# Will this change to a Trainium2 kernel pass its check?

The kernel runs 3 model parts in a row (tinyllama, hgrn, minicpm2) on the 8 cores of one Trainium2 chip. It is written with Tile and Bass and kept as a source tree under src/, which a build step joins into one file. The check builds it, runs it in the instruction-level simulator with the race detector on, and compares the outputs with a reference. The source before the change passes.

## The change

~~~diff
--- a/src/common/arena.py
+++ b/src/common/arena.py
@@ -3,6 +3,7 @@
 F32, BF16 = mybir.dt.float32, mybir.dt.bfloat16
 EPS = 1e-6
 RA, RB, RC, RD = (24576 * i for i in range(4))
+RAT, RBT, RDT = RA + 23040, RB + 23040, RD + 15360
 RXS, RX = 4, 6144
 RX0 = 4 * 24576
 TXR = RX0 + RXS * RX
@@ -12,28 +13,31 @@
 W0 = Y0 + 12288
 E0 = W0 + 16896
 C0 = E0 + 8448
-BYTES = C0 + 12928
+Z0 = C0 + 12928
+BYTES = Z0 + 1280
+HT, WT = H0 + 12288, W0 + 13824
 TABLE = {
     "rx": (RX0, [128, RXS, 3072], BF16),
     "txr": (TXR, [128, 4608], BF16),
     "t_qkv": (RA, [128, 16, 384], BF16),
-    "t_kv": (RD, [128, 2, 16, 64], BF16),
     "t_o": (RA + 12288, [128, 16, 256], BF16),
     "t_gate": (RB, [128, 16, 704], BF16),
     "t_up": (RC, [128, 16, 704], BF16),
+    "t_kv": (RD, [128, 2, 16, 64], BF16),
     "t_down": (RD, [128, 6, 2048], BF16),
-    "h_yuf": (RB, [128, 3, 12, 192], BF16),
-    "h_o": (RB + 13824, [96, 2, 1536], BF16),
-    "h_gate": (RC, [128, 12, 512], BF16),
-    "h_up": (RC + 12288, [128, 12, 512], BF16),
-    "h_down": (RD, [128, 4, 1536], BF16),
-    "m_kraw": (RA, [128, 5, 24, 64], BF16),
-    "m_qkv": (RA + 15360, [128, 12, 320], BF16),
-    "m_up": (RA, [128, 12, 480], BF16),
-    "m_v": (RB, [128, 5, 24, 64], BF16),
-    "m_o": (RB + 15360, [64, 3, 1536], BF16),
-    "m_gate": (RD + 12288, [128, 12, 480], BF16),
-    "m_down": (RC, [128, 4, 1536], BF16),
+    "h_yuf": (RA, [128, 3, 12, 192], BF16),
+    "h_o": (RA + 13824, [96, 2, 1536], BF16),
+    "h_gate": (H0, [128, 12, 512], BF16),
+    "h_up": (Y0, [128, 12, 512], BF16),
+    "h_down": (X0, [128, 4, 1536], BF16),
+    "m_kraw": (RB, [128, 24, 5, 64], BF16),
+    "m_qkv": (RB + 15360, [128, 12, 320], BF16),
+    "kT": (RC, [128, 12, 640], BF16),
+    "m_o": (RC + 15360, [64, 3, 1536], BF16),
+    "m_v": (RD, [128, 24, 5, 64], BF16),
+    "m_gate": (RA, [128, 12, 480], BF16),
+    "m_up": (RA + 11520, [128, 12, 480], BF16),
+    "m_down": (RB, [128, 4, 1536], BF16),
     "xt": (X0, [128, 3, 2048], BF16),
     "hT": (H0, [128, 16, 384], BF16),
     "junk": (Y0, [128, 2048], BF16),
@@ -52,7 +56,7 @@
     "tu": (W0 + 12288, [128, 2, 192], F32),
     "x1": (W0 + 13824, [128, 2, 384], F32),
     "rxa": (W0 + 3072, [128, 2304], BF16),
-    "hx": (Y0, [128, 2, 12, 192], BF16),
+    "hx": (RDT, [128, 2, 12, 192], BF16),
     "zf": (W0, [96, 2, 192], F32),
     "tf": (W0 + 1536, [96, 2, 192], F32),
     "keep": (W0 + 3072, [96, 2, 192], F32),
@@ -60,7 +64,7 @@
     "trail": (W0 + 6144, [96, 2, 2, 192], F32),
     "zy": (W0 + 9216, [96, 2, 192], F32),
     "ty": (W0 + 10752, [96, 2, 192], F32),
-    "ts": (Y0 + 9216, [96, 2, 2, 192], BF16),
+    "ts": (RAT, [96, 2, 2, 192], BF16),
     "raw2": (E0, [128, 2, 3, 96], BF16),
     "own2": (E0 + 1152, [128, 2, 3, 96], F32),
     "own2g": (E0 + 3456, [128, 2, 3, 96], F32),
@@ -93,36 +97,35 @@
     "rb": (C0 + 9824, [128, 2, 192], F32),
     "sq": (C0 + 11360, [128, 384], BF16),
     "diag": (C0 + 12128, [96, 2, 96], F32),
-    "xr": (X0, [128, 8, 72], F32),
-    "x3": (X0 + 2304, [128, 288], BF16),
-    "h3": (X0 + 2880, [128, 288], BF16),
-    "x4": (X0 + 3456, [128, 288], F32),
-    "qkv3": (X0 + 4608, [24, 5, 64], F32),
-    "new3": (X0 + 5888, [24, 5, 64], BF16),
-    "rope3": (X0 + 6528, [24, 4, 128], F32),
-    "qblk": (X0 + 8576, [128, 940], BF16),
-    "p3": (X0 + 10464, [72, 641], BF16),
-    "tg3": (Y0, [128, 96], F32),
-    "th3": (Y0 + 384, [128, 96], F32),
-    "tw3": (Y0 + 768, [128, 96], F32),
-    "tu3": (Y0 + 1152, [128, 96], F32),
-    "hid3": (Y0 + 1536, [128, 4, 24], BF16),
-    "tx3": (Y0 + 1728, [128, 2, 288], BF16),
-    "pT3": (Y0 + 2880, [128, 5, 72], BF16),
-    "pick": (Y0 + 3616, [24, 72], BF16),
-    "vexp": (Y0 + 3776, [72, 128], BF16),
-    "diag3": (Y0 + 4032, [72, 72], BF16),
-    "mixT": (Y0 + 4192, [64, 3, 24], BF16),
-    "knew": (Y0 + 4352, [128, 12], BF16),
-    "trig3": (Y0 + 4384, [24, 2, 32], BF16),
-    "top3": (Y0 + 4512, [72, 3], F32),
-    "r3": (Y0 + 4544, [24, 4], F32),
-    "diag24": (Y0 + 4576, [24, 24], F32),
-    "rb24": (Y0 + 4672, [128, 2, 24], F32),
-    "sq3": (Y0 + 4864, [128, 288], BF16),
-    "y2": (Y0 + 5440, [128, 288], BF16),
-    "rows2": (Y0 + 6016, [24, 1536], BF16),
-    "kT": (H0, [128, 12, 640], BF16),
+    "xr": (RDT, [128, 8, 72], F32),
+    "x3": (RDT + 2304, [128, 288], BF16),
+    "h3": (RDT + 2880, [128, 288], BF16),
+    "x4": (RDT + 3456, [128, 288], F32),
+    "qkv3": (RDT + 4608, [24, 5, 64], F32),
+    "rows2": (RDT + 4608, [24, 1536], BF16),
+    "new3": (RDT + 5888, [24, 5, 64], BF16),
+    "rope3": (RDT + 6560, [24, 4, 128], F32),
+    "qblk": (WT, [128, 940], BF16),
+    "pT3": (WT + 1888, [128, 5, 72], BF16),
+    "mixT": (WT + 2624, [64, 3, 24], BF16),
+    "pick": (WT + 2784, [24, 72], BF16),
+    "p3": (HT, [72, 641], BF16),
+    "tg3": (HT + 1312, [128, 96], F32),
+    "th3": (HT + 1696, [128, 96], F32),
+    "tw3": (HT + 2080, [128, 96], F32),
+    "tu3": (HT + 2464, [128, 96], F32),
+    "hid3": (HT + 2848, [128, 4, 24], BF16),
+    "tx3": (RBT, [128, 2, 288], BF16),
+    "vexp": (RBT + 1152, [72, 128], BF16),
+    "sq3": (Z0, [128, 288], BF16),
+    "y2": (Z0, [128, 288], BF16),
+    "diag3": (Z0 + 576, [72, 72], BF16),
+    "knew": (Z0 + 736, [128, 12], BF16),
+    "trig3": (Z0 + 768, [24, 2, 32], BF16),
+    "top3": (Z0 + 896, [72, 3], F32),
+    "r3": (Z0 + 928, [24, 4], F32),
+    "diag24": (Z0 + 960, [24, 24], F32),
+    "rb24": (Z0 + 1056, [128, 2, 24], F32),
 }
 def open_all(nc, base, psum):
     m = SimpleNamespace(ps=psum)
--- a/src/common/consts.py
+++ b/src/common/consts.py
@@ -32,15 +32,17 @@
     pool.wait_ge(k.s.vz, 3)
     for h in range(2):
         pool.tensor_tensor(out=m.parity[:, h : h + 1], in0=m.diag[0:8, h, 0:1], in1=m.diag[0:8, h, 1:2], op=ALU.add).then_inc(cst, 1)
-def vectors(k, nd):
+def first(k):
     nc, m, s = k.nc, k.m, k.s
-    nc.scalar.dma_start(out=m.g0[:], in_=k.ins["tinyllama_g_a"][:].rearrange("(p k) -> p k", p=128)).then_inc(s.vin, 16)
+    nc.scalar.dma_start(out=m.g0[:], in_=k.ins["tinyllama_g_a"][:].rearrange("(p k) -> p k", p=128)).then_inc(s.g0, 16)
     nc.scalar.wait_ge(s.vz, 1)
     for key, (row, rows) in VEC.items():
         v = k.ins[key]
         nc.scalar.dma_start(out=m.vraw[row : row + rows, 0 : v.shape[0] // rows], in_=v[:].rearrange("(r n) -> r n", r=rows)).then_inc(s.vin, 16)
-    nc.tensor.wait_ge(s.cst, READY)
-    nc.tensor.wait_ge(s.vin, 16 * (len(VEC) + 1))
+def vectors(k, nd):
+    nc, m, s = k.nc, k.m, k.s
+    nc.tensor.wait_ge(s.vin, 16 * len(VEC))
+    nc.tensor.wait_ge(s.eD, nd - 2)
     pt = bank(m, nd % 3, BF16)[:, 0:64]
     nc.tensor.transpose(pt, m.vraw[:], m.ident[0:64, 0:64]).then_inc(s.fD, 1)
     nc.vector.wait_ge(s.fD, nd + 1)
--- a/src/common/ffn.py
+++ b/src/common/ffn.py
@@ -11,11 +11,13 @@
     nc, m, s = k.nc, k.m, k.s
     tok = rb[0].shape[1]
     def step(q):
-        (*weights, n), (j, i) = pairs[q // 2], divmod(q, 2)
+        (*weights, n, loaded), (j, i) = pairs[q // 2], divmod(q, 2)
         u, w = u0 + j, (u0 + j) % 2
         def fill(t):
             for wait in ready if q == 0 else ():
                 nc.tensor.wait_ge(*wait)
+            if i == 0 and loaded:
+                nc.tensor.wait_ge(*loaded)
             nc.tensor.wait_ge(s.eD, t - 2)
             for b in range(nb):
                 op = nc.tensor.matmul(bank(m, t % 3)[0:n, 0:tok], weights[i](b), x(b), start=b == 0, stop=b == nb - 1)
--- a/src/common/sems.py
+++ b/src/common/sems.py
@@ -1,9 +1,9 @@
 from types import SimpleNamespace
 from src.common.arena import RXS
-LDS = 16
+LDS = 18
 NAMES = (
     *("fD", "eD", "fA", "eA"),
-    *("cst", "vz", "vin", "cred"),
+    *("cst", "vz", "vin", "g0", "cred"),
     *("trig", "own", "kv", "sq", "ms", "rstd", "rope", "mx", "rcp", "nm", "pv", "mixed"),
     *("pay", "sqd", "powd", "dgd", "th", "tw", "hid"),
     *("hx", "tf", "rec", "ts", "ownd"),
--- a/src/common/stream.py
+++ b/src/common/stream.py
@@ -1,4 +1,4 @@
-DMAS = (4, 4, 4, 4, 4, 5, 4, 4, 4, 4, 4, 4, 5, 4, 4, 4)
+DMAS = (4, 4, 4, 4, 4, 4, 4, 4, 4, 4, 4, 4, 4, 4, 4, 4, 4, 4)
 def fetch(k, n, parts, *after):
     sp = k.nc.sync
     assert len(parts) == DMAS[n]
--- a/src/hgrn/feed.py
+++ b/src/hgrn/feed.py
@@ -3,9 +3,9 @@
 def hidden(k, c, u, piece, rb):
     m, s = k.m, k.s
     rx = exchange.view(k, piece, 288)
-    pairs = [(*[lambda b, t=t, j=j: t[:, b, 128 * j : 128 * j + 128] for t in (m.h_gate, m.h_up)], 128) for j in range(STEPS)]
+    pairs = [(*[lambda b, t=t, j=j: t[:, b, 128 * j : 128 * j + 128] for t in (m.h_gate, m.h_up)], 128, None) for j in range(STEPS)]
     hid = lambda j: m.hid[:, j, 192 * c : 192 * c + 192]
-    ready = [exchange.arrived(k, piece), stream.loaded(k, 9)]
+    ready = [exchange.arrived(k, piece), stream.loaded(k, 8), stream.loaded(k, 9)]
     return ffn.hidden(k, u, pairs, lambda b: block(rx, b), NB, (m.rb[:, c], lambda: (s.eA, rb())), hid, ready)
 def down(k, c, nd, na, u, sent, turns=TURNS):
     m, s = k.m, k.s
@@ -18,7 +18,7 @@
     rx = exchange.view(k, piece, 288)
     x = lambda b: rx[:, 2 * (b // 3) + 1, 96 * (b % 3) + 72 : 96 * (b % 3) + 96]
     gate, up = (lambda b, j, t=t: t[:, b, 128 * j : 128 * j + 128] for t in (m.h_gate, m.h_up))
-    nd = ffn.thin(k, nd, 0, NB, x, gate, up, (m.rb[:, 1, 168:192], (s.eA, rb)), [exchange.arrived(k, piece), stream.loaded(k, 9)])
+    nd = ffn.thin(k, nd, 0, NB, x, gate, up, (m.rb[:, 1, 168:192], (s.eA, rb)), [exchange.arrived(k, piece), stream.loaded(k, 8), stream.loaded(k, 9)])
     weights = lambda i, b: m.h_down[:, i, 128 * b : 128 * b + 128]
     return ffn.thin_sums(k, nd, STEPS, lambda i: m.hid3[:, i, :], weights, m.tx3[:, 0], [(s.tn, 3), stream.loaded(k, 10)])
 
--- a/src/hgrn/gates.py
+++ b/src/hgrn/gates.py
@@ -23,7 +23,7 @@
     def fill(q, w):
         def write(t):
             if q == 0:
-                nc.tensor.wait_ge(*stream.loaded(k, 7))
+                nc.tensor.wait_ge(*stream.loaded(k, 6))
             nc.tensor.wait_ge(s.eD, t - 2)
             for i in range(2):
                 for b in range(NB):
--- a/src/hgrn/mix.py
+++ b/src/hgrn/mix.py
@@ -4,6 +4,6 @@
     m, s = k.m, k.s
     weights = lambda i, b: m.h_o[:, i, 128 * b : 128 * b + 128]
     parts = m.txr[:, 2304 * c : 2304 * c + 2304]
-    ready = [(s.ts, c + 1), stream.loaded(k, 8)]
+    ready = [(s.ts, c + 1), stream.loaded(k, 7)]
     return ffn.down(k, nd, na, TURNS, 2, lambda i: m.ts[:, c, i, :], weights, lambda p: unit_place(parts, p), ready, sent)
 
--- a/src/hgrn/plan.py
+++ b/src/hgrn/plan.py
@@ -5,17 +5,18 @@
     m, ins = k.m, k.ins
     w = [blocks(ins[f"hgrn_w_{x}"], 0, 12) for x in "yuf"]
     parts = [(m.h_yuf[:, 2], w[2]), (m.h_yuf[:, 1], w[1]), *halves(m.h_yuf[:, 0], ins["hgrn_w_y"], 12)]
-    stream.fetch(k, 7, parts, *after)
+    stream.fetch(k, 6, parts, *after)
 def o(k):
     w = k.ins["hgrn_w_o"]
-    stream.fetch(k, 8, [(k.m.h_o[:, i, 768 * h : 768 * h + 768], w[96 * i : 96 * i + 96, 768 * h : 768 * h + 768]) for i in range(2) for h in range(2)])
-def gate_up(k):
-    stream.fetch(k, 9, halves(k.m.h_gate, k.ins["hgrn_w_mgate"], 12) + halves(k.m.h_up, k.ins["hgrn_w_mup"], 12))
+    stream.fetch(k, 7, [(k.m.h_o[:, i, 768 * h : 768 * h + 768], w[96 * i : 96 * i + 96, 768 * h : 768 * h + 768]) for i in range(2) for h in range(2)])
+def gate_up(k, *after):
+    stream.fetch(k, 8, stream.quarters(k.m.h_gate, k.ins["hgrn_w_mgate"], 12), *after)
+    stream.fetch(k, 9, stream.quarters(k.m.h_up, k.ins["hgrn_w_mup"], 12))
 def down(k, *after):
     stream.fetch(k, 10, stream.quarters(k.m.h_down, k.ins["hgrn_w_mdown"], 4), *after)
 def own(k, c, rx, arrived):
-    sp = k.nc.sync
-    sp.wait_ge(*arrived)
-    src = rx.rearrange("p s (j t) -> p (s j) t", j=2)[:, bass.ds((k.pid // 2) * 3, 3), bass.ds((k.pid % 2) * 96, 96)]
-    sp.dma_start(out=k.m.raw2[:, c], in_=src).then_inc(k.s.raw[c], 16)
+    q, pid = k.nc.scalar, k.pid_act
+    q.wait_ge(*arrived)
+    src = rx.rearrange("p s (j t) -> p (s j) t", j=2)[:, bass.ds((pid // 2) * 3, 3), bass.ds((pid % 2) * 96, 96)]
+    q.dma_start(out=k.m.raw2[:, c], in_=src).then_inc(k.s.raw[c], 16)
 
--- a/src/main.py
+++ b/src/main.py
@@ -10,7 +10,7 @@
     return {**t_config.SHARDS, **h_config.SHARDS, **m_config.SHARDS}
 def tile_stack_tinyllama_hgrn_minicpm2_kernel(tc, ins, outs):
     nc = tc.nc
-    k = SimpleNamespace(nc=nc, tc=tc, ins=ins, pid=nc.sync.partition_id(), s=sems.open_all(tc))
+    k = SimpleNamespace(nc=nc, tc=tc, ins=ins, pid=nc.sync.partition_id(), pid_act=nc.scalar.partition_id(), s=sems.open_all(tc))
     y0d = [nc.dram_tensor(f"y0d{c}", [8, 96, 512], BF16) for c in range(2)]
     y1d = [nc.dram_tensor(f"y1d{c}", [8, 96, 384], BF16) for c in range(2)]
     base = (nc.sbuf_base + 31) // 32 * 32
--- a/src/minicpm2/attend.py
+++ b/src/minicpm2/attend.py
@@ -46,13 +46,14 @@
     nc.tensor.wait_ge(s.m3, 5)
     nc.tensor.wait_ge(s.eD, nd)
     nc.tensor.wait_ge(s.eA, expanded)
-    nc.tensor.wait_ge(*stream.loaded(k, 12))
+    nc.tensor.wait_ge(*stream.loaded(k, 13))
     nc.tensor.matmul(ps, m.vexp[:], m.diag3[:], start=True, stop=False, skip_group_check=True)
     for j in range(PAIRS):
         for i in range(BLK):
-            last = j == PAIRS - 1 and i == BLK - 1
-            w = m.m_v[:, i, 2 * j : 2 * j + 2, :].rearrange("p b e -> p (b e)")
-            op = nc.tensor.matmul(ps[:, 6 * j : 6 * j + 6], w, m.pT3[:, i, 6 * j : 6 * j + 6], start=False, stop=last, skip_group_check=True)
+            for half in range(2):
+                at = 6 * j + 3 * half
+                out = ps[64 * half : 64 * half + 64, at : at + 3]
+                op = nc.tensor.matmul(out, m.m_v[:, 2 * j + half, i, :], m.pT3[:, i, at : at + 3], start=False, stop=i == BLK - 1, skip_group_check=True)
     op.then_inc(s.fD, 1)
     view = ps.rearrange("p (j h g) -> p h g j", h=2, g=G)
     nc.vector.wait_ge(s.fD, nd + 1)
--- a/src/minicpm2/feed.py
+++ b/src/minicpm2/feed.py
@@ -6,17 +6,17 @@
 def output(k, nd, mixed):
     m, s = k.m, k.s
     weights = lambda i, b: m.m_o[:, i, 128 * b : 128 * b + 128]
-    return ffn.thin_sums(k, nd, G, lambda i: m.mixT[:, i, :], weights, m.tx3[:, 1], [(s.eD, mixed), stream.loaded(k, 13)])
+    return ffn.thin_sums(k, nd, G, lambda i: m.mixT[:, i, :], weights, m.tx3[:, 1], [(s.eD, mixed), stream.loaded(k, 14)])
 def hidden(k, nd, rb):
     nc, m, s = k.nc, k.m, k.s
     x = lambda b: m.h3[:, 24 * b : 24 * b + 24]
     gate, up = (lambda b, j, t=t: t[:, b, HIDDEN[j] : HIDDEN[j] + 128] for t in (m.m_gate, m.m_up))
-    ready = [(s.m3, 6), stream.loaded(k, 11), stream.loaded(k, 14)]
+    ready = [(s.m3, 6), stream.loaded(k, 15), stream.loaded(k, 16)]
     nd = ffn.thin(k, nd, 1, NB, x, gate, up, (m.rb24[:, 0], (s.eA, rb)), ready)
     nc.vector.wait_ge(s.tn, 6)
     nc.vector.memset(m.hid3[0:32, 3, :], 0.0).then_inc(s.m3, 1)
     weights = lambda i, b: m.m_down[:, i, 128 * b : 128 * b + 128]
-    return ffn.thin_sums(k, nd, 4, lambda i: m.hid3[:, i, :], weights, m.tx3[:, 0], [(s.m3, 8), stream.loaded(k, 15)], (s.sent3, 16))
+    return ffn.thin_sums(k, nd, 4, lambda i: m.hid3[:, i, :], weights, m.tx3[:, 0], [(s.m3, 8), stream.loaded(k, 17)], (s.sent3, 16))
 def close(k, nd):
     nc, m, s = k.nc, k.m, k.s
     v = nc.vector
--- a/src/minicpm2/keys.py
+++ b/src/minicpm2/keys.py
@@ -6,10 +6,11 @@
 def pair(k, j, na):
     nc, m, s = k.nc, k.m, k.s
     pt = bank(m, 3 + na % 3, BF16)[:, 0:640]
-    nc.tensor.wait_ge(*stream.loaded(k, 5))
+    nc.tensor.wait_ge(*stream.loaded(k, 11))
     nc.tensor.wait_ge(s.eA, na - 2)
     for i in range(BLK):
-        op = nc.tensor.transpose(pt[:, 128 * i : 128 * i + 128], m.m_kraw[:, i, 2 * j : 2 * j + 2, :].rearrange("p b e -> p (b e)"), m.ident[:])
+        for half in range(2):
+            op = nc.tensor.transpose(pt[64 * half : 64 * half + 64, 128 * i : 128 * i + 128], m.m_kraw[:, 2 * j + half, i, :], m.ident[:])
     op.then_inc(s.fA, 1)
     nc.scalar.wait_ge(s.fA, na + 1)
     nc.scalar.activation(out=m.kT[:, j, :], in_=pt, func=ACTF.Copy).then_inc(s.eA, 1)
--- a/src/minicpm2/plan.py
+++ b/src/minicpm2/plan.py
@@ -5,25 +5,25 @@
     for i, key in enumerate(("cos", "sin")):
         k.nc.sync.dma_start(out=k.m.trig3[:, i], in_=k.ins[f"minicpm2_{key}"][0:1, :].to_broadcast([24, 32])).then_inc(k.s.trig3, 16)
 def _past(tile, past):
-    rows = past[:, 0, :, :].rearrange("b (p k) e -> p k b e", k=BLK)
-    return [(tile[:, i], rows[:, i]) for i in range(BLK)]
+    rows = past[:, 0, :, :].rearrange("b (p k) e -> p b (k e)", k=BLK)
+    flat = tile[:].rearrange("p b k e -> p b (k e)")
+    return [(flat[:, 6 * i : 6 * i + 6], rows[:, 6 * i : 6 * i + 6]) for i in range(4)]
 def keys(k, *after):
-    stream.fetch(k, 5, _past(k.m.m_kraw, k.ins["minicpm2_k_past"]), *after)
+    stream.fetch(k, 11, _past(k.m.m_kraw, k.ins["minicpm2_k_past"]), *after)
 def qkv(k):
     m, ins = k.m, k.ins
     parts = halves(m.m_qkv[:, :, 0:192], ins["minicpm2_w_q"], 12)
     parts += [(m.m_qkv[:, :, at : at + 64], blocks(ins[f"minicpm2_{key}"], 0, 12)) for at, key in ((192, "w_k"), (256, "w_v"))]
-    stream.fetch(k, 6, parts)
-def gate(k):
-    stream.fetch(k, 11, quarters(k.m.m_gate, k.ins["minicpm2_w_gate"], 12))
+    stream.fetch(k, 12, parts)
 def values(k, *after):
-    stream.fetch(k, 12, _past(k.m.m_v, k.ins["minicpm2_v_past"]), *after)
+    stream.fetch(k, 13, _past(k.m.m_v, k.ins["minicpm2_v_past"]), *after)
 def o(k):
     w = k.ins["minicpm2_w_o"][:, :].rearrange("(g e) n -> e g n", g=3)
-    stream.fetch(k, 13, [(k.m.m_o[:, :, 384 * i : 384 * i + 384], w[:, :, 384 * i : 384 * i + 384]) for i in range(4)])
-def up(k, *after):
-    stream.fetch(k, 14, quarters(k.m.m_up, k.ins["minicpm2_w_up"], 12), *after)
+    stream.fetch(k, 14, [(k.m.m_o[:, :, 384 * i : 384 * i + 384], w[:, :, 384 * i : 384 * i + 384]) for i in range(4)])
+def gate_up(k, *after):
+    stream.fetch(k, 15, quarters(k.m.m_gate, k.ins["minicpm2_w_gate"], 12), *after)
+    stream.fetch(k, 16, quarters(k.m.m_up, k.ins["minicpm2_w_up"], 12))
 def down(k, *after):
     w = k.ins["minicpm2_w_down"]
-    stream.fetch(k, 15, [(k.m.m_down[:, i], w[at : at + 128, :]) for i, at in enumerate(HIDDEN)], *after)
+    stream.fetch(k, 17, [(k.m.m_down[:, i], w[at : at + 128, :]) for i, at in enumerate(HIDDEN)], *after)
 
--- a/src/minicpm2/project.py
+++ b/src/minicpm2/project.py
@@ -7,7 +7,7 @@
     nc, m, s = k.nc, k.m, k.s
     ps = bank(m, nd % 3)[0:24, 0:320]
     nc.tensor.wait_ge(s.m3, 1)
-    nc.tensor.wait_ge(*stream.loaded(k, 6))
+    nc.tensor.wait_ge(*stream.loaded(k, 12))
     nc.tensor.wait_ge(s.eD, nd - 2)
     for b in range(NB):
         op = nc.tensor.matmul(ps, m.h3[:, 24 * b : 24 * b + 24], m.m_qkv[:, b, :], start=b == 0, stop=b == NB - 1)
--- a/src/schedule.py
+++ b/src/schedule.py
@@ -22,10 +22,13 @@
     t_plan.qkv(k)
     t_plan.small(k)
     t_plan.o(k)
-    t_plan.gate_up(k)
-    e0 = consts.vectors(k, 0)
+    t_plan.gate_up(k, 0)
+    t_plan.gate_up(k, 1)
+    consts.first(k)
     embed.pack(k)
+    e0 = 0
     nd, na = embed.run(k, e0), 0
+    nd = consts.vectors(k, nd)
     seen, exped, turned = {}, {}, {}
     def step(u):
         nonlocal nd, na
@@ -48,7 +51,6 @@
             seen[t - 1] = nd
     nd = project.flip(k, 2, nd)
     seen[2] = nd
-    t_plan.down(k, (s.kv, 34), exchange.arrived(k, 1))
     for u in range(15):
         step(u)
         if u == 10:
@@ -90,8 +92,12 @@
         exchange.gather(k, 2 + c, m.txp[:, c], s.sent[c])
         exchange.let_go(k, c)
         sums(c, 192, 2, 1 + c, 0)()
-    m_plan.keys(k, (s.fD, nd))
-    m_plan.qkv(k)
+    t_plan.gate_up(k, 2, exchange.arrived(k, 3))
+    t_plan.down(k, (s.kv, 34))
+    h_plan.gates(k, (s.fD, nd))
+    h_plan.o(k)
+    h_plan.gate_up(k, exchange.arrived(k, 1))
+    h_plan.down(k)
     def key(j):
         def run():
             nonlocal na
@@ -113,15 +119,10 @@
         pool.wait_ge(s.eA, na)
         exchange.scatter(k, 4 + c, m.txr[:, 0:3072].rearrange("p (s f) -> p s f", s=8), s.sentr[0])
         exchange.let_go(k, 2 + c)
-    downed = na
-    for j in range(12):
-        key(j)()
-    turned = na
-    h_plan.gates(k, (s.fD, gated))
-    h_plan.o(k)
-    h_plan.gate_up(k)
-    h_plan.down(k, (s.fA, downed))
-    m_plan.gate(k)
+    m_plan.keys(k, (s.fD, gated))
+    m_plan.qkv(k)
+    m_plan.values(k, (s.fA, na), exchange.arrived(k, 7))
+    m_plan.o(k)
     gates.biases(k)
     for c in range(2):
         gates.gain(k, c, exchange.view(k, 6 + c, 384), exchange.arrived(k, 6 + c))
@@ -136,7 +137,9 @@
         nd = pipeline.run(nd, steps)
         if c == 0:
             sums(1, 192, 2, 4, 16)()
-        merge.prepare(k, c)
+            for j in range(12):
+                key(j)()
+            turned = na
     for c in range(2):
         nd, na = h_mix.run(k, c, nd, na, (s.sentr[0], 32))
         pool.wait_ge(s.eD, nd)
@@ -146,13 +149,13 @@
         exchange.let_go(k, 6 + c)
     nd0, na0 = nd, na
     for c in range(2):
+        merge.prepare(k, c)
         nd = pipeline.run(nd, [merge.mixed(k, c, 8 + c, 48, summed, 2 + c)])
         sums(c, 96, 3, 5 + c, 32)()
     merge.residual(k, nd)
-    m_plan.values(k, (s.fA, na0), (s.eD, nd0))
-    m_plan.o(k)
     m_plan.small(k)
-    m_plan.up(k, (s.eA, turned))
+    m_plan.gate_up(k, (s.fA, na0), (s.eD, nd0), exchange.arrived(k, 11))
+    m_plan.down(k)
     enter.clear(k)
     steps = h_feed.hidden(k, 0, u, 10, rb(0))
     steps[2:2] = [root(0, 48, None, 1536, 4)]
@@ -173,7 +176,6 @@
     flipped, expanded = nd, na
     m_attend.scores(k, [(s.eD, flipped), (s.eA, turned)])
     nd = pipeline.run(nd, steps[4:], 0)
-    m_plan.down(k, (s.fD, nd))
     m_attend.softmax(k)
     nd = m_attend.turn(k, nd)
     nd = m_attend.mix(k, nd, expanded)
--- a/src/tinyllama/embed.py
+++ b/src/tinyllama/embed.py
@@ -1,5 +1,6 @@
 from concourse import mybir
 from src.common.arena import BF16, EPS, bank
+from src.common.consts import READY
 from src.tinyllama.config import D
 ALU, ACTF = mybir.AluOpType, mybir.ActivationFunctionType
 def pack(k):
@@ -9,6 +10,8 @@
         nc.gpsimd.tensor_copy(out=m.t_qkv[:, :, 256 + 64 * i : 320 + 64 * i], in_=m.t_kv[:, i]).then_inc(s.kv, 1)
 def run(k, nd):
     nc, m, s = k.nc, k.m, k.s
+    nc.tensor.wait_ge(s.cst, READY)
+    nc.vector.wait_ge(s.g0, 16)
     for t in range(3):
         nc.scalar.wait_ge(s.xin[t], 16)
         nc.scalar.wait_ge(s.sq, t)
--- a/src/tinyllama/feed.py
+++ b/src/tinyllama/feed.py
@@ -4,9 +4,12 @@
     m, s = k.m, k.s
     rx = exchange.view(k, piece, 384)
     x = lambda b: rx[:, b // 2, 192 * (b % 2) : 192 * (b % 2) + 192]
-    pairs = [(*[lambda b, t=t, at=at, n=n: t[:, b, at : at + n] for t in (m.t_gate, m.t_up)], n) for at, n in HIDDEN]
+    loads = {0: stream.loaded(k, 2), 2: stream.loaded(k, 3), 4: stream.loaded(k, 4)}
+    pairs = []
+    for j, (at, n) in enumerate(HIDDEN):
+        pairs.append((*[lambda b, t=t, at=at, n=n: t[:, b, at : at + n] for t in (m.t_gate, m.t_up)], n, loads.get(j)))
     hid = lambda j: m.hid[0 : HIDDEN[j][1], j, 192 * c : 192 * c + 192]
-    ready = [exchange.arrived(k, piece), stream.loaded(k, 2), stream.loaded(k, 3)]
+    ready = [exchange.arrived(k, piece)]
     return ffn.hidden(k, u, pairs, x, NB, (m.rb[:, c], lambda: (s.eA, rb())), hid, ready)
 def down(k, c, nd, na, u, sent):
     m, s = k.m, k.s
@@ -14,5 +17,5 @@
     weights = lambda i, b: m.t_down[0 : HIDDEN[i][1], i, 128 * b : 128 * b + 128]
     place = lambda pair: m.txr[:, 192 * pair[0] : 192 * pair[0] + 384].rearrange("p (j t) -> p j t", j=2)
     turns = [(2 * q, 2 * q + 1) for q in range(8)]
-    return ffn.down(k, nd, na, turns, len(HIDDEN), hid, weights, place, [(s.hid, u), stream.loaded(k, 4)], (s.sentr[0], sent))
+    return ffn.down(k, nd, na, turns, len(HIDDEN), hid, weights, place, [(s.hid, u), stream.loaded(k, 5)], (s.sentr[0], sent))
 
--- a/src/tinyllama/plan.py
+++ b/src/tinyllama/plan.py
@@ -18,12 +18,15 @@
     sp.dma_start(out=m.own[:], in_=own.rearrange("(t p) n -> p t n", p=96)).then_inc(k.s.own, 16)
 def o(k):
     stream.fetch(k, 1, stream.quarters(k.m.t_o, k.ins["tinyllama_w_o"], 16))
-def gate_up(k):
-    stream.fetch(k, 2, stream.quarters(k.m.t_gate, k.ins["tinyllama_w_gate"], 16))
-    stream.fetch(k, 3, stream.quarters(k.m.t_up, k.ins["tinyllama_w_up"], 16))
+def gate_up(k, i, *after):
+    cols = slice(256 * i, min(256 * i + 256, 704))
+    parts = []
+    for t, key in ((k.m.t_gate, "gate"), (k.m.t_up, "up")):
+        parts += stream.halves(t[:, :, cols], k.ins[f"tinyllama_w_{key}"][:, cols], 16)
+    stream.fetch(k, 2 + i, parts, *after)
 def down(k, *after):
     w, t = k.ins["tinyllama_w_down"], k.m.t_down
     parts = [(t[:, 2 * i : 2 * i + 2], blocks(w, 256 * i, 2)) for i in range(2)]
     parts += [(t[0:96, 4 + i], w[512 + 96 * i : 608 + 96 * i, :]) for i in range(2)]
-    stream.fetch(k, 4, parts, *after)
+    stream.fetch(k, 5, parts, *after)
 
~~~

## Review

The diff moves many tiles in src/common/arena.py and reorders the fetches in src/schedule.py. Starting from the schedule hunks: which fetches, waits and pipeline steps surround the moved calls from the first hunk on, as they stand before the change?

~~~text
$ cat -n src/schedule.py | sed -n '12,91p'
12	from src.tinyllama import feed as t_feed
13	from src.tinyllama import mix as t_mix
14	from src.tinyllama import plan as t_plan
15	from src.tinyllama import project
16	ROWS0 = [192 * j + 96 * h for h in range(2) for j in range(2)]
17	ROWS1 = [96 * j for j in range(3)]
18	def attention(k):
19	    m, s, pool = k.m, k.s, k.nc.gpsimd
20	    consts.matrices(k)
21	    t_plan.x(k)
22	    t_plan.qkv(k)
23	    t_plan.small(k)
24	    t_plan.o(k)
25	    t_plan.gate_up(k)
26	    e0 = consts.vectors(k, 0)
27	    embed.pack(k)
28	    nd, na = embed.run(k, e0), 0
29	    seen, exped, turned = {}, {}, {}
30	    def step(u):
31	        nonlocal nd, na
32	        if u < 12:
33	            na = attend.scores(k, u, na, seen[u // 4], turned.get(u - 3))
34	            exped[u] = na
35	        if 1 <= u < 13:
36	            attend.weigh(k, u - 1, exped[u - 1])
37	        if 2 <= u < 14:
38	            on_d = u % 2 == 0
39	            attend.turn(k, u - 2, nd if on_d else na)
40	            nd, na = nd + on_d, na + (not on_d)
41	            turned[u - 2] = (s.eD, nd) if on_d else (s.eA, na)
42	        if u >= 3:
43	            attend.mix(k, u - 3, turned[u - 3], 2 if u >= 11 else 0)
44	    for t in range(3):
45	        na = project.qkv(k, t, na, e0 + 2 * t + 2)
46	        if t:
47	            nd = project.flip(k, t - 1, nd)
48	            seen[t - 1] = nd
49	    nd = project.flip(k, 2, nd)
50	    seen[2] = nd
51	    t_plan.down(k, (s.kv, 34), exchange.arrived(k, 1))
52	    for u in range(15):
53	        step(u)
54	        if u == 10:
55	            attend.collect(k, 8, 0, 192, 0, 0)
56	            attend.collect(k, 8, 192, 256, 1, 0)
57	            pool.wait_ge(s.mixed, 1)
58	            exchange.gather(k, 0, m.txp[:, 0], s.sent[0])
59	    attend.collect(k, 12, 256, 384, 1, 64)
60	    pool.wait_ge(s.mixed, 3)
61	    exchange.gather(k, 1, m.txp[:, 1], s.sent[1])
62	    return nd, na
63	def layers(k, y0d, y1d):
64	    m, s, pool = k.m, k.s, k.nc.gpsimd
65	    nd, na = attention(k)
66	    at, y0, y1 = {}, {}, {}
67	    def sums(c, n, blocks, sqd, sent):
68	        def run():
69	            nonlocal na
70	            na = norm.sums(k, c, na, n, blocks, (s.sqd, sqd), sent)
71	            at["summed"] = na
72	        return run
73	    def root(c, got, owners, d, r):
74	        def run():
75	            nonlocal na
76	            na = norm.root(k, c, na, got, owners, d, r)
77	        return run
78	    def spread(c, r):
79	        def run():
80	            nonlocal na
81	            na = norm.spread(k, c, na, r)
82	            at["rb", c] = na
83	        return run
84	    summed = lambda: at["summed"]
85	    rb = lambda c: lambda: at["rb", c]
86	    at["summed"] = 0
87	    for c in range(2):
88	        nd = t_mix.run(k, c, nd, exchange.view(k, c, 384), exchange.arrived(k, c), 16, summed())
89	        pool.wait_ge(s.pay, 1 + c)
90	        exchange.gather(k, 2 + c, m.txp[:, c], s.sent[c])
91	        exchange.let_go(k, c)
~~~

Lines 50-51 and 87-91 showed t_plan.down fetched behind (s.kv, 34) and piece 1 before the steps, while t_mix and the gathers run later. The later hunks move the hgrn and minicpm2 fetches; what order and waits do the next lines of layers and the key transposes give them?

~~~text
$ cat -n src/schedule.py | sed -n '92,171p'
92	        sums(c, 192, 2, 1 + c, 0)()
93	    m_plan.keys(k, (s.fD, nd))
94	    m_plan.qkv(k)
95	    def key(j):
96	        def run():
97	            nonlocal na
98	            na = keys.pair(k, j, na)
99	        return run
100	    u = 0
101	    for c in range(2):
102	        steps = t_feed.hidden(k, c, u, 2 + c, rb(c))
103	        steps[2:2] = [root(c, 16, 8, 2048, c)]
104	        steps[4:4] = [spread(c, c)]
105	        if c:
106	            steps[7:7] = [close.step(k, 0, 4, 32, summed, y0)]
107	            steps[11:11] = [sums(0, 192, 2, 3, 16), rows.step(k, 0, 512, ROWS0, lambda: (s.eD, y0[0]), 0, y0d[0], s.root0)]
108	        nd = pipeline.run(nd, steps)
109	        u += 6
110	        gated = nd
111	        nd, na = t_feed.down(k, c, nd, na, u, 16 * c)
112	        pool.wait_ge(s.eD, nd)
113	        pool.wait_ge(s.eA, na)
114	        exchange.scatter(k, 4 + c, m.txr[:, 0:3072].rearrange("p (s f) -> p s f", s=8), s.sentr[0])
115	        exchange.let_go(k, 2 + c)
116	    downed = na
117	    for j in range(12):
118	        key(j)()
119	    turned = na
120	    h_plan.gates(k, (s.fD, gated))
121	    h_plan.o(k)
122	    h_plan.gate_up(k)
123	    h_plan.down(k, (s.fA, downed))
124	    m_plan.gate(k)
125	    gates.biases(k)
126	    for c in range(2):
127	        gates.gain(k, c, exchange.view(k, 6 + c, 384), exchange.arrived(k, 6 + c))
128	        h_plan.own(k, c, exchange.view(k, 6 + c, 384), exchange.arrived(k, 6 + c))
129	        steps = gates.steps(k, c, rb(c))
130	        steps[1:1] = [root(c, 32, 6, 1536, 2 + c)]
131	        steps[3:3] = [spread(c, 2 + c)]
132	        if c == 0:
133	            steps[4:4] = [close.step(k, 1, 5, 32, summed, y0)]
134	        else:
135	            steps[5:5] = [rows.step(k, 1, 512, ROWS0, lambda: (s.eD, y0[1]), 0, y0d[1], s.root0)]
136	        nd = pipeline.run(nd, steps)
137	        if c == 0:
138	            sums(1, 192, 2, 4, 16)()
139	        merge.prepare(k, c)
140	    for c in range(2):
141	        nd, na = h_mix.run(k, c, nd, na, (s.sentr[0], 32))
142	        pool.wait_ge(s.eD, nd)
143	        pool.wait_ge(s.eA, na)
144	        pool.wait_ge(s.raw[c], 16)
145	        exchange.scatter(k, 8 + c, m.txr[:, 2304 * c : 2304 * c + 2304].rearrange("p (s f) -> p s f", s=8), s.sentr[c])
146	        exchange.let_go(k, 6 + c)
147	    nd0, na0 = nd, na
148	    for c in range(2):
149	        nd = pipeline.run(nd, [merge.mixed(k, c, 8 + c, 48, summed, 2 + c)])
150	        sums(c, 96, 3, 5 + c, 32)()
151	    merge.residual(k, nd)
152	    m_plan.values(k, (s.fA, na0), (s.eD, nd0))
153	    m_plan.o(k)
154	    m_plan.small(k)
155	    m_plan.up(k, (s.eA, turned))
156	    enter.clear(k)
157	    steps = h_feed.hidden(k, 0, u, 10, rb(0))
158	    steps[2:2] = [root(0, 48, None, 1536, 4)]
159	    steps[4:4] = [spread(0, 4)]
160	    nd = pipeline.run(nd, [*steps, root(1, 48, None, 1536, 5), spread(1, 5)])
161	    u += 4
162	    nd = h_feed.last(k, nd, 11, at["rb", 1])
163	    pool.wait_ge(s.eD, nd)
164	    exchange.gather(k, 12, m.tx3[:, 0], s.sent3)
165	    nd, na = h_feed.down(k, 0, nd, na, u, 48)
166	    scatter_y1(k, 0, nd, na)
167	    nd, na = enter.run(k, nd, na, 0)
168	    nd = m_project.qkv(k, nd, 9)
169	    steps = h_feed.hidden(k, 1, u, 11, rb(1))
170	    u += 4
171	    nd = pipeline.run(nd, steps[:4], 0)
~~~

Lines 93-170 showed the order: t feed, keys, hgrn gates with merge.prepare inside their loop, h_mix, merge.mixed, then h_feed. Candidate hazards: shared bytes after the arena moves, fetches that lost waits, and merge.prepare moved late. Which tiles of src/common/arena.py lie at X0, H0, Y0, W0, and RA to RD before the change?

~~~text
$ cat -n src/common/arena.py | sed -n '1,76p'
1	from types import SimpleNamespace
2	from concourse import mybir
3	F32, BF16 = mybir.dt.float32, mybir.dt.bfloat16
4	EPS = 1e-6
5	RA, RB, RC, RD = (24576 * i for i in range(4))
6	RXS, RX = 4, 6144
7	RX0 = 4 * 24576
8	TXR = RX0 + RXS * RX
9	X0 = TXR + 9216
10	H0 = X0 + 12288
11	Y0 = H0 + 15360
12	W0 = Y0 + 12288
13	E0 = W0 + 16896
14	C0 = E0 + 8448
15	BYTES = C0 + 12928
16	TABLE = {
17	    "rx": (RX0, [128, RXS, 3072], BF16),
18	    "txr": (TXR, [128, 4608], BF16),
19	    "t_qkv": (RA, [128, 16, 384], BF16),
20	    "t_kv": (RD, [128, 2, 16, 64], BF16),
21	    "t_o": (RA + 12288, [128, 16, 256], BF16),
22	    "t_gate": (RB, [128, 16, 704], BF16),
23	    "t_up": (RC, [128, 16, 704], BF16),
24	    "t_down": (RD, [128, 6, 2048], BF16),
25	    "h_yuf": (RB, [128, 3, 12, 192], BF16),
26	    "h_o": (RB + 13824, [96, 2, 1536], BF16),
27	    "h_gate": (RC, [128, 12, 512], BF16),
28	    "h_up": (RC + 12288, [128, 12, 512], BF16),
29	    "h_down": (RD, [128, 4, 1536], BF16),
30	    "m_kraw": (RA, [128, 5, 24, 64], BF16),
31	    "m_qkv": (RA + 15360, [128, 12, 320], BF16),
32	    "m_up": (RA, [128, 12, 480], BF16),
33	    "m_v": (RB, [128, 5, 24, 64], BF16),
34	    "m_o": (RB + 15360, [64, 3, 1536], BF16),
35	    "m_gate": (RD + 12288, [128, 12, 480], BF16),
36	    "m_down": (RC, [128, 4, 1536], BF16),
37	    "xt": (X0, [128, 3, 2048], BF16),
38	    "hT": (H0, [128, 16, 384], BF16),
39	    "junk": (Y0, [128, 2048], BF16),
40	    "qk": (Y0, [128, 3, 5, 64], F32),
41	    "turned": (Y0 + 3840, [128, 3, 5, 64], BF16),
42	    "v": (Y0 + 5760, [128, 3, 64], BF16),
43	    "qkT": (Y0 + 6144, [128, 3, 384], BF16),
44	    "e": (Y0 + 8448, [128, 3, 384], BF16),
45	    "rope": (W0, [128, 2, 4, 160], F32),
46	    "own": (W0 + 5120, [96, 4, 256], BF16),
47	    "pT": (W0 + 7168, [128, 3, 384], BF16),
48	    "hid": (W0, [128, 6, 384], BF16),
49	    "tg": (W0 + 7680, [128, 2, 192], F32),
50	    "th": (W0 + 9216, [128, 2, 192], F32),
51	    "tw": (W0 + 10752, [128, 2, 192], F32),
52	    "tu": (W0 + 12288, [128, 2, 192], F32),
53	    "x1": (W0 + 13824, [128, 2, 384], F32),
54	    "rxa": (W0 + 3072, [128, 2304], BF16),
55	    "hx": (Y0, [128, 2, 12, 192], BF16),
56	    "zf": (W0, [96, 2, 192], F32),
57	    "tf": (W0 + 1536, [96, 2, 192], F32),
58	    "keep": (W0 + 3072, [96, 2, 192], F32),
59	    "zu": (W0 + 4608, [96, 2, 192], F32),
60	    "trail": (W0 + 6144, [96, 2, 2, 192], F32),
61	    "zy": (W0 + 9216, [96, 2, 192], F32),
62	    "ty": (W0 + 10752, [96, 2, 192], F32),
63	    "ts": (Y0 + 9216, [96, 2, 2, 192], BF16),
64	    "raw2": (E0, [128, 2, 3, 96], BF16),
65	    "own2": (E0 + 1152, [128, 2, 3, 96], F32),
66	    "own2g": (E0 + 3456, [128, 2, 3, 96], F32),
67	    "x2": (E0 + 5760, [128, 2, 3, 96], F32),
68	    "xs": (E0 + 8064, [128, 3, 24], F32),
69	    "ident": (C0, [128, 128], BF16),
70	    "ones": (C0 + 256, [128, 128], BF16),
71	    "causal": (C0 + 512, [128, 128], BF16),
72	    "identf": (C0 + 768, [128, 128], F32),
73	    "onesf": (C0 + 1280, [128, 128], F32),
74	    "half": (C0 + 1792, [128, 1], F32),
75	    "eps": (C0 + 1824, [128, 1], F32),
76	    "parity": (C0 + 1856, [8, 2], F32),
~~~

Printed table and diff: hx now starts at RD + 15360, inside t_down (RD, 6*2048*2 = 24576 bytes); h_gate covers hT, h_up covers Y0, h_down covers xt, qblk lies over the first 1880 of the 3072 bytes of x1. Also open: SP waits on pieces 3, 7, 11, and the half transposes. Which engine in src/hgrn/gates.py writes and reads hx, and behind which waits?

~~~text
$ cat -n src/hgrn/gates.py | sed -n '1,76p'
1	from concourse import mybir
2	from src.common import stream
3	from src.common.arena import bank
4	from src.common.consts import VEC, column
5	from src.hgrn.config import NB
6	ALU, ACTF = mybir.AluOpType, mybir.ActivationFunctionType
7	def biases(k):
8	    at = VEC["hgrn_b_f"][0]
9	    both = k.m.vec[0:96, at : at + 2]
10	    k.nc.vector.tensor_scalar(out=k.m.bias[:], in0=both, scalar1=0.5, scalar2=0.75, op0=ALU.mult, op1=ALU.add).then_inc(k.s.rec, 1)
11	def gain(k, c, rx, arrived):
12	    nc, m, s = k.nc, k.m, k.s
13	    nc.vector.wait_ge(*arrived)
14	    for b in range(NB):
15	        x = rx[:, b // 2, 192 * (b % 2) : 192 * (b % 2) + 192]
16	        nc.vector.tensor_scalar(out=m.hx[:, c, b, :], in0=x, scalar1=column(k, "hgrn_g_a", b), scalar2=None, op0=ALU.mult).then_inc(s.hx, 1)
17	def steps(k, c, rb):
18	    nc, m, s = k.nc, k.m, k.s
19	    v, r = nc.vector, 1 + 4 * c
20	    rms = m.rb[0:96, c].unsqueeze(1).to_broadcast([96, 2, 192])
21	    place = lambda t: bank(m, t % 3)[0:96, 0:384].rearrange("p (i t) -> p i t", i=2)
22	    first = {}
23	    def fill(q, w):
24	        def write(t):
25	            if q == 0:
26	                nc.tensor.wait_ge(*stream.loaded(k, 7))
27	            nc.tensor.wait_ge(s.eD, t - 2)
28	            for i in range(2):
29	                for b in range(NB):
30	                    if q == 0 and i == 0:
31	                        nc.tensor.wait_ge(s.hx, NB * c + b + 1)
32	                    op = nc.tensor.matmul(place(t)[:, i, :], m.h_yuf[:, w, b, 96 * i : 96 * i + 96], m.hx[:, c, b, :], start=b == 0, stop=b == NB - 1, skip_group_check=True)
33	            op.then_inc(s.fD, 1)
34	        return write
35	    def scale(q, z):
36	        def write(t):
37	            first[q] = t + 1
38	            if q == 0:
39	                v.wait_ge(s.eA, rb())
40	                v.wait_ge(s.ts, c)
41	            v.wait_ge(s.fD, t + 1)
42	            v.tensor_tensor(out=z[:], in0=place(t), in1=rms, op=ALU.mult).then_inc(s.eD, 1)
43	            if q == 0:
44	                nc.scalar.wait_ge(s.eD, t + 1)
45	                for i in range(2):
46	                    op = nc.scalar.activation(out=m.tf[:, i], in_=m.zf[:, i], func=ACTF.Tanh, scale=0.5, bias=m.bias[:, i : i + 1])
47	                op.then_inc(s.tf, 1)
48	            if q == 2:
49	                nc.scalar.wait_ge(s.eD, t + 1)
50	                nc.scalar.activation(out=m.ty[:], in_=m.zy[:], func=ACTF.Tanh, scale=0.5).then_inc(s.tf, 1)
51	                recur()
52	        return write
53	    def recur():
54	        v.wait_ge(s.tf, 2 * c + 1)
55	        v.tensor_scalar(out=m.keep[:], in0=m.tf[:], scalar1=0.5, scalar2=0.5, op0=ALU.mult, op1=ALU.add)
56	        v.tensor_scalar(out=m.zf[:], in0=m.tf[:], scalar1=-0.5, scalar2=0.5, op0=ALU.mult, op1=ALU.add).then_inc(s.rec, 1)
57	        v.wait_ge(s.rec, r + 1)
58	        v.wait_ge(s.eD, first[1])
59	        for i in range(2):
60	            op = v.scalar_tensor_tensor(out=m.zu[:, i], in0=m.zu[:, i], scalar=column(k, "hgrn_b_u", i, 96), in1=m.zf[:, i], op0=ALU.add, op1=ALU.mult)
61	        op.then_inc(s.rec, 1)
62	        v.wait_ge(s.rec, r + 2)
63	        for i in range(2):
64	            start = m.trail[:, 0, i, 191:192] if c else 0.0
65	            op = v.tensor_tensor_scan(out=m.trail[:, c, i], data0=m.keep[:, i], data1=m.zu[:, i], initial=start, op0=ALU.mult, op1=ALU.add)
66	        op.then_inc(s.rec, 1)
67	        v.wait_ge(s.tf, 2 * c + 2)
68	        v.wait_ge(s.eD, first[2])
69	        v.scalar_tensor_tensor(out=m.zy[:], in0=m.ty[:], scalar=1.0, in1=m.zy[:], op0=ALU.add, op1=ALU.mult).then_inc(s.rec, 1)
70	        v.wait_ge(s.rec, r + 4)
71	        v.scalar_tensor_tensor(out=m.ts[:, c], in0=m.zy[:], scalar=0.5, in1=m.trail[:, c], op0=ALU.mult, op1=ALU.mult).then_inc(s.ts, 1)
72	    return [(fill(q, w), scale(q, z)) for q, (w, z) in enumerate(((2, m.zf), (1, m.zu), (0, m.zy)))]
~~~

DVE writes hx[:, 0] at RD + 15360 + 0 to 4608 (12*192*2) behind arrived(6), and PE reads it behind s.hx. The second t_feed.down may still be reading t_down blocks 3 and 4 there (4096 bytes each). In what order does the shared down of src/common/ffn.py place PE fills, DVE copies and ACT copies?

~~~text
$ cat -n src/common/ffn.py | sed -n '8,76p'
8	    nc.vector.wait_ge(s.tw, u + 1)
9	    nc.vector.scalar_tensor_tensor(out=hid, in0=m.tw[0:n, w, 0:tok], scalar=0.5, in1=m.tu[0:n, w, 0:tok], op0=ALU.mult, op1=ALU.mult).then_inc(s.hid, 1)
10	def hidden(k, u0, pairs, x, nb, rb, hid, ready):
11	    nc, m, s = k.nc, k.m, k.s
12	    tok = rb[0].shape[1]
13	    def step(q):
14	        (*weights, n), (j, i) = pairs[q // 2], divmod(q, 2)
15	        u, w = u0 + j, (u0 + j) % 2
16	        def fill(t):
17	            for wait in ready if q == 0 else ():
18	                nc.tensor.wait_ge(*wait)
19	            nc.tensor.wait_ge(s.eD, t - 2)
20	            for b in range(nb):
21	                op = nc.tensor.matmul(bank(m, t % 3)[0:n, 0:tok], weights[i](b), x(b), start=b == 0, stop=b == nb - 1)
22	            op.then_inc(s.fD, 1)
23	        def drain(t):
24	            nc.vector.wait_ge(s.fD, t + 1)
25	            if q == 0:
26	                nc.vector.wait_ge(*rb[1]())
27	            if i and u >= 2:
28	                nc.vector.wait_ge(s.hid, u - 1)
29	            nc.vector.tensor_tensor(out=(m.tg, m.tu)[i][0:n, w, 0:tok], in0=bank(m, t % 3)[0:n, 0:tok], in1=rb[0][0:n], op=ALU.mult).then_inc(s.eD, 1)
30	            if i == 0:
31	                nc.scalar.wait_ge(s.eD, t + 1)
32	                if u >= 2:
33	                    nc.scalar.wait_ge(s.tw, u - 1)
34	                nc.scalar.activation(out=m.th[0:n, w, 0:tok], in_=m.tg[0:n, w, 0:tok], func=ACTF.Tanh, scale=0.5).then_inc(s.th, 1)
35	            elif j:
36	                _gate(k, u - 1, pairs[j - 1][2], tok, hid(j - 1))
37	            if q == 2 * len(pairs) - 1:
38	                nc.vector.wait_ge(s.eD, t + 1)
39	                _gate(k, u, n, tok, hid(j))
40	        return fill, drain
41	    return [step(q) for q in range(2 * len(pairs))]
42	def down(k, nd, na, pairs, steps, hid, weights, out, ready, sent, between=lambda q: None):
43	    nc, m, s = k.nc, k.m, k.s
44	    for w in ready:
45	        nc.tensor.wait_ge(*w)
46	    for q, pair in enumerate(pairs):
47	        on_d = q % 2 == 0
48	        t = (nd if on_d else na) + q // 2
49	        ps = bank(m, t % 3 + (0 if on_d else 3))[:, 0:384].rearrange("p (j t) -> p j t", j=2)
50	        nc.tensor.wait_ge(s.eD if on_d else s.eA, t - 2)
51	        for j, block in enumerate(pair):
52	            for i in range(steps):
53	                op = nc.tensor.matmul(ps[:, j, :], weights(i, block), hid(i), start=i == 0, stop=i == steps - 1, skip_group_check=True)
54	        op.then_inc(s.fD if on_d else s.fA, 1)
55	        between(q)
56	        place = out(pair)
57	        if len(place.shape) == 4:
58	            ps = ps.rearrange("p j (h t) -> p j h t", h=2)
59	        if on_d:
60	            nc.vector.wait_ge(s.fD, t + 1)
61	            if q == 0:
62	                nc.vector.wait_ge(*sent)
63	            nc.vector.tensor_copy(out=place, in_=ps).then_inc(s.eD, 1)
64	        else:
65	            nc.scalar.wait_ge(s.fA, t + 1)
66	            if q == 1:
67	                nc.scalar.wait_ge(*sent)
68	            nc.scalar.activation(out=place, in_=ps, func=ACTF.Copy).then_inc(s.eA, 1)
69	    return nd + (len(pairs) + 1) // 2, na + len(pairs) // 2
70	def thin(k, nd, r, nb, x, gate, up, rb, ready):
71	    nc, m, s = k.nc, k.m, k.s
72	    ps = bank(m, nd % 3)[:, 0:192].rearrange("p (i m t) -> p i m t", i=2, m=4)
73	    nc.tensor.wait_ge(s.eD, nd - 2)
74	    for w in ready:
75	        nc.tensor.wait_ge(*w)
76	    for i, weights in enumerate((gate, up)):
~~~

ffn.py lines 46-68: DVE copies even q, ACT odd q, so with the 8 turns of t_down PE fills q=7 (blocks 14, 15) with no later DVE copy in that call. Its t_down[:, 3] slice spans RD + 12288 + 3584 = 15872 to 16384, inside hx[:, 0]. Who issues piece 6, and on which queue?

~~~text
$ grep -rnE 'exchange\.gather|exchange\.scatter|def (gather|scatter|arrived|let_go|view|step|collect)|root0|s\.cred|dma_start|remote|partition_id' src
src/main.py:13:    k = SimpleNamespace(nc=nc, tc=tc, ins=ins, pid=nc.sync.partition_id(), s=sems.open_all(tc))
src/main.py:24:    nc.sync.dma_start(out=outs[2][:, :], in_=k.m.rows2[:])
src/minicpm2/plan.py:6:        k.nc.sync.dma_start(out=k.m.trig3[:, i], in_=k.ins[f"minicpm2_{key}"][0:1, :].to_broadcast([24, 32])).then_inc(k.s.trig3, 16)
src/schedule.py:30:    def step(u):
src/schedule.py:58:            exchange.gather(k, 0, m.txp[:, 0], s.sent[0])
src/schedule.py:61:    exchange.gather(k, 1, m.txp[:, 1], s.sent[1])
src/schedule.py:90:        exchange.gather(k, 2 + c, m.txp[:, c], s.sent[c])
src/schedule.py:107:            steps[11:11] = [sums(0, 192, 2, 3, 16), rows.step(k, 0, 512, ROWS0, lambda: (s.eD, y0[0]), 0, y0d[0], s.root0)]
src/schedule.py:114:        exchange.scatter(k, 4 + c, m.txr[:, 0:3072].rearrange("p (s f) -> p s f", s=8), s.sentr[0])
src/schedule.py:135:            steps[5:5] = [rows.step(k, 1, 512, ROWS0, lambda: (s.eD, y0[1]), 0, y0d[1], s.root0)]
src/schedule.py:145:        exchange.scatter(k, 8 + c, m.txr[:, 2304 * c : 2304 * c + 2304].rearrange("p (s f) -> p s f", s=8), s.sentr[c])
src/schedule.py:164:    exchange.gather(k, 12, m.tx3[:, 0], s.sent3)
src/schedule.py:182:    exchange.gather(k, 13, m.tx3[:, 1], s.sent4)
src/schedule.py:191:    exchange.gather(k, 14, m.tx3[:, 0], s.sent3)
src/schedule.py:194:def scatter_y1(k, c, nd, na):
src/schedule.py:198:    exchange.scatter(k, 15 + c, k.m.txr[:, 2304 * c : 2304 * c + 2304].rearrange("p (s f) -> p s f", s=8), s.sentr[c])
src/schedule.py:211:        (s.cred, 208),
src/schedule.py:216:        (s.root0, 32),
src/common/stream.py:8:        sp.dma_start(out=out, in_=in_).then_inc(k.s.ld[n], 16)
src/common/rows.py:3:def step(k, c, n, parts, ready, sent, dram, arr):
src/common/consts.py:37:    nc.scalar.dma_start(out=m.g0[:], in_=k.ins["tinyllama_g_a"][:].rearrange("(p k) -> p k", p=128)).then_inc(s.vin, 16)
src/common/consts.py:41:        nc.scalar.dma_start(out=m.vraw[row : row + rows, 0 : v.shape[0] // rows], in_=v[:].rearrange("(r n) -> r n", r=rows)).then_inc(s.vin, 16)
src/common/ffn.py:13:    def step(q):
src/common/exchange.py:3:def view(k, p, f, rows=128):
src/common/exchange.py:6:def arrived(k, p):
src/common/exchange.py:11:def gather(k, p, tx, sent):
src/common/exchange.py:14:    k.nc.gpsimd.remote_dma_broadcast_einops(rx, tx, k.s.arr[SLOT[p]], sent, repeat="R p f -> S p R f")
src/common/exchange.py:15:def scatter(k, p, tx, sent):
src/common/exchange.py:18:    k.nc.gpsimd.remote_dma_broadcast_einops(rx, tx, k.s.arr[SLOT[p]], sent, rearrange="R P S F -> S P R F")
src/common/exchange.py:19:def let_go(k, p):
src/common/exchange.py:20:    k.nc.gpsimd.remote_sem_update_broadcast(k.s.free[SLOT[p]], k.s.cred)
src/common/exchange.py:23:    k.nc.gpsimd.remote_dma_broadcast_einops(m.stat[:, c, 0:n], m.txs[:, c, 0:n], k.s.stat[c], k.s.sents[c], repeat="R p f -> S (R p) f")
src/common/exchange.py:25:    k.nc.gpsimd.remote_dma_broadcast_einops(dram, tx, arr, k.s.sentw[c], repeat="R p f -> S R p f")
src/common/sems.py:12:FRESH = ("xr", "root0", "root1")
src/common/store.py:5:            nc.sync.dma_start(out=dst, in_=d[:, :, 256 * h : 256 * h + 256].rearrange("s t f -> t s f"))
src/common/store.py:10:            nc.sync.dma_start(out=dst, in_=d[h::2, :, :].rearrange("a t f -> t a f"))
src/tinyllama/close.py:4:def step(k, c, piece, sent, summed, mark):
src/tinyllama/close.py:19:        exchange.gather(k, piece + 2, m.txp[:, c], s.sent[c])
src/tinyllama/plan.py:6:        k.nc.sync.dma_start(out=k.m.xt[:, t, :], in_=k.ins["tinyllama_x"][t * 128 : t * 128 + 128, :]).then_inc(k.s.xin[t], 16)
src/tinyllama/plan.py:11:        k.nc.sync.dma_start(out=m.t_kv[:, i], in_=rows(key)).then_inc(k.s.kv, 16)
(47 lines in all)
~~~

The grep showed pool issuing piece 6 from src/tinyllama/close.py line 19 (piece 4 + 2), inside the c=1 hidden steps of schedule line 106, thus ahead of the second t_feed.down; y1, y0 and store rows also listed. What do arrived, gather, credits and slots in src/common/exchange.py require before piece 6 counts as arrived?

~~~text
$ cat -n src/common/exchange.py | sed -n '1,30p'
1	SLOT = (0, 1, 2, 3, 0, 1, 2, 3, 0, 1, 2, 3, 0, 1, 0, 4, 2)
2	ROUND = (0, 0, 0, 0, 1, 1, 1, 1, 2, 2, 2, 2, 3, 3, 4, 0, 3)
3	def view(k, p, f, rows=128):
4	    slot = k.m.rxa[:] if SLOT[p] == 4 else k.m.rx[:, SLOT[p]]
5	    return slot[0:rows, 0 : 8 * f].rearrange("p (s f) -> p s f", s=8)
6	def arrived(k, p):
7	    return k.s.arr[SLOT[p]], 16 * (ROUND[p] + 1)
8	def _room(k, p):
9	    if ROUND[p]:
10	        k.nc.gpsimd.wait_ge(k.s.free[SLOT[p]], 16 * ROUND[p])
11	def gather(k, p, tx, sent):
12	    _room(k, p)
13	    rx = view(k, p, tx.free_size(), tx.shape[0])
14	    k.nc.gpsimd.remote_dma_broadcast_einops(rx, tx, k.s.arr[SLOT[p]], sent, repeat="R p f -> S p R f")
15	def scatter(k, p, tx, sent):
16	    _room(k, p)
17	    rx = view(k, p, tx.shape[2])
18	    k.nc.gpsimd.remote_dma_broadcast_einops(rx, tx, k.s.arr[SLOT[p]], sent, rearrange="R P S F -> S P R F")
19	def let_go(k, p):
20	    k.nc.gpsimd.remote_sem_update_broadcast(k.s.free[SLOT[p]], k.s.cred)
21	def share(k, c, n):
22	    m = k.m
23	    k.nc.gpsimd.remote_dma_broadcast_einops(m.stat[:, c, 0:n], m.txs[:, c, 0:n], k.s.stat[c], k.s.sents[c], repeat="R p f -> S (R p) f")
24	def rows(k, dram, tx, arr, c):
25	    k.nc.gpsimd.remote_dma_broadcast_einops(dram, tx, arr, k.s.sentw[c], repeat="R p f -> S R p f")
~~~

The earlier grep put the gather of piece + 2 at line 19 of src/tinyllama/close.py, in a step of the c=1 hidden list. Which waits on DVE, ACT and pool stand around that gather in close.py, and who reads x1 there?

~~~text
$ cat -n src/tinyllama/close.py | sed -n '1,30p'
1	from concourse import mybir
2	from src.common import exchange, fold
3	ALU, ACTF = mybir.AluOpType, mybir.ActivationFunctionType
4	def step(k, c, piece, sent, summed, mark):
5	    nc, m, s = k.nc, k.m, k.s
6	    def fill(t):
7	        mark[c] = t + 1
8	        fold.fill(k, t, exchange.view(k, piece, 384), exchange.arrived(k, piece))
9	    def drain(t):
10	        nc.vector.wait_ge(s.fD, t + 1)
11	        nc.vector.wait_ge(s.sent[c], sent)
12	        v = lambda x: x.rearrange("p (j t) -> p j t", j=2)
13	        x1 = m.x1[:, :, 192 * c : 192 * c + 192]
14	        nc.vector.tensor_tensor(out=v(m.txp[:, c]), in0=v(fold.total(m, t, 384)), in1=x1, op=ALU.add).then_inc(s.eD, 1)
15	        nc.scalar.wait_ge(s.eD, t + 1)
16	        nc.scalar.wait_ge(s.fA, summed())
17	        nc.scalar.activation(out=m.sq[:], in_=m.txp[:, c], func=ACTF.Square).then_inc(s.sqd, 1)
18	        nc.gpsimd.wait_ge(s.eD, t + 1)
19	        exchange.gather(k, piece + 2, m.txp[:, c], s.sent[c])
20	        exchange.let_go(k, piece)
21	    return fill, drain
~~~

exchange.py lines 1-13 and close.py lines 18-20: piece 6 uses slot 2, needs slot credits from piece 2, and is gathered by pool ahead of the second down, so its arrival needs no end of that down; line 14 reads x1 on DVE, through the view of line 13. Which lib limits bear on the new BYTES and three added semaphores?

~~~text
$ grep -rnE '(sbuf|SBUF)_?(size|base|limit|bytes|top|end|usable|capacity)\w* *(=|:|->)|(num|max|NUM|MAX)_?(sem|SEM)\w* *(=|:)|sem_?(end|range|limit|base)\w* *=' lib/concourse
(library or docs, not printed)
~~~

Beside the limits, the diff writes transposes and matmuls at output partitions 64 to 128 in src/minicpm2/keys.py and attend.py, which the build might reject. Which lines of lib check the output base partition, tile position or shape of matmul and transpose?

~~~text
$ grep -rnE 'def (matmul|transpose)\b|tile_position|quadrant|base_partition|start_partition|skip_group_check' lib/concourse/bass.py
(library or docs, not printed)
~~~

The lib grep pointed to lib/concourse/bass.py line 1826, where sbuf_base and sbuf_top come from one pair; the second grep showed scale-row rules but no matmul position check, so output partition 64 stays open. What size of SBUF do the lines before 1826 give for arena bytes 211584 (210304 + 1280)?

~~~text
$ cat -n lib/concourse/bass.py | sed -n '1775,1834p'
(library or docs, not printed)
~~~

Which lines of src assert the arena or base against SBUF, wait on s.hx or touch hx or t_down, or place PE outputs at partition 64? The names come from the diff and from gates.py.

~~~text
$ grep -rnE '\bhx\b|t_down|sbuf_|BYTES|64 :|64 \* |half \* 64|p0 :|s\.raw|pid_act|s\.vin' src
src/main.py:16:    base = (nc.sbuf_base + 31) // 32 * 32
src/main.py:17:    with nc.sbuf_tensor("arena", [128, arena.BYTES // 4], F32), nc.psum_tensor("banks", [128, 4096], F32) as psum:
src/minicpm2/project.py:34:            op = nc.tensor.transpose(pt[64 * half : 64 * half + 64, i, :], m.new3[:, i, :], m.ident[0:24, 0:24])
src/minicpm2/project.py:40:        rows = slice(64 * half, 64 * half + 64)
src/minicpm2/project.py:49:        op = nc.tensor.matmul(ps[:, 64 * half : 64 * half + 64], m.pick[:], m.new3[:, 4, :], start=half == 0, stop=half == 1, skip_group_check=True)
src/minicpm2/attend.py:60:        op = nc.vector.tensor_copy(out=m.mixT[:, :, half::2], in_=view[64 * half : 64 * half + 64, half])
src/schedule.py:144:        pool.wait_ge(s.raw[c], 16)
src/common/arena.py:15:BYTES = C0 + 12928
src/common/arena.py:24:    "t_down": (RD, [128, 6, 2048], BF16),
src/common/arena.py:55:    "hx": (Y0, [128, 2, 12, 192], BF16),
src/common/arena.py:130:        setattr(m, name, nc.alloc_sbuf_tensor_at(name, shape, dtype, offset=base + at))
src/common/consts.py:37:    nc.scalar.dma_start(out=m.g0[:], in_=k.ins["tinyllama_g_a"][:].rearrange("(p k) -> p k", p=128)).then_inc(s.vin, 16)
src/common/consts.py:41:        nc.scalar.dma_start(out=m.vraw[row : row + rows, 0 : v.shape[0] // rows], in_=v[:].rearrange("(r n) -> r n", r=rows)).then_inc(s.vin, 16)
src/common/consts.py:43:    nc.tensor.wait_ge(s.vin, 16 * (len(VEC) + 1))
src/common/sems.py:9:    *("hx", "tf", "rec", "ts", "ownd"),
src/tinyllama/feed.py:14:    weights = lambda i, b: m.t_down[0 : HIDDEN[i][1], i, 128 * b : 128 * b + 128]
src/tinyllama/project.py:37:        op = nc.tensor.transpose(pt[64 * half : 64 * half + 64, 2, :], m.turned[:, t, HEADS, :], m.ident[:])
src/tinyllama/plan.py:25:    w, t = k.ins["tinyllama_w_down"], k.m.t_down
src/tinyllama/embed.py:9:        nc.gpsimd.tensor_copy(out=m.t_qkv[:, :, 256 + 64 * i : 320 + 64 * i], in_=m.t_kv[:, i]).then_inc(s.kv, 1)
src/tinyllama/attend.py:8:    n, lo, at = 128 * (i + 1), 64 * (h % 2), slice(128 * i, 128 * i + 128)
src/tinyllama/attend.py:49:    lo = 64 * (h % 2)
src/hgrn/gates.py:16:        nc.vector.tensor_scalar(out=m.hx[:, c, b, :], in0=x, scalar1=column(k, "hgrn_g_a", b), scalar2=None, op0=ALU.mult).then_inc(s.hx, 1)
src/hgrn/gates.py:31:                        nc.tensor.wait_ge(s.hx, NB * c + b + 1)
src/hgrn/gates.py:32:                    op = nc.tensor.matmul(place(t)[:, i, :], m.h_yuf[:, w, b, 96 * i : 96 * i + 96], m.hx[:, c, b, :], start=b == 0, stop=b == NB - 1, skip_group_check=True)
src/hgrn/merge.py:7:    v.wait_ge(s.raw[c], 16)
src/hgrn/plan.py:20:    sp.dma_start(out=k.m.raw2[:, c], in_=src).then_inc(k.s.raw[c], 16)
~~~

The last lines show 64-partition transposes already in both project.py files and the arena taken whole in main.py line 17; the lines of bass.py gave no SBUF size, so that limit stays open. The grep of src shows gates.py line 16 as the line writing hx and feed.py line 14 as the t_down reader. Does the simulator report the overlap of hx with t_down as a race?

## Verdict

1. The change moves hx from Y0 to RD + 15360, inside t_down (RD, 24576 bytes). Before, the two shared no byte.
2. hx[:, 0] covers offsets 15360 to 19968 of RD. t_down[:, 3] starts at 3*4096 = 12288; columns 1792 to 2047 lie at 15872 to 16384, under hx[:, 0, 1] and hx[:, 0, 2].
3. ffn.py lines 46-68 with the 8 turns: PE fills q=7 (blocks 14, 15) last, and ACT copies it. The last DVE copy is q=6, which waits for fill 6 alone.
4. DVE then runs gates.biases and gates.gain (schedule 125-127). gates.py line 13 waits for piece 6. close.py line 19 gathers piece 6 within the c=1 hidden steps, ahead of the second down; exchange.py lines 8-13 ask slot credits of piece 2. Nothing read makes that arrival follow fill q=7, so DVE writes hx while PE may read t_down: this should fire.
5. m_v over t_down waits for (s.fA, na) and piece 7; fill q=7 increments fA, and PE is in order: closed.
6. m_kraw over t_gate, and kT over t_up behind load 11, wait for (s.fD, gated), the last hidden fill: closed.
7. Still open: SBUF size for 211584 bytes, semaphore limit, qblk over x1 and PSUM groups of the half matmuls, each weighed as less likely than step 4.

Forecast: data race.

## The check

~~~text
tile_stack_tinyllama_hgrn_minicpm2.py: 35 modules, 1505 lines
E   concourse.bass_interp.WorkerRaceCondition: Worker process crashed during simulation: 6 (exit code 1)
E   Worker 6 raised bass_rust.RaceCondition: Single-core race (core 5)
E   WRITE(timed_kernel/hx_137) without proper synchronization with prior op READ(timed_kernel/t_down_105) which is PE instruction #847, but this WRITE is only synchronized with PE instructions through #843.
E   Prior Instruction I-1792 :  PE Matmult out=[dt.float32@banks_set+2560:[[4096, 128], [1, 192]]] in=[dt.bfloat16@timed_kernel/hid_130_set+1344:[[2304, 128], [1, 192]], dt.bfloat16@timed_kernel/t_down_105_set+7936:[[12288, 128], [1, 128]]] start_tensor_calc=False stop_tensor_calc=False tile_size=(128, 128) tile_position=(0, 0)  layer=timed_kernel
E   Current Instruction I-1830 : DVE TensorScalarPtr out=[dt.bfloat16@timed_kernel/hx_137_set+192:[[4608, 128], [1, 192]]] in=[dt.bfloat16@timed_kernel/rx_98_set+6336:[[12288, 128], [1, 192]], dt.float32@timed_kernel/vec_160_set+3:[[64, 128], [1, 1]]] op0=AluOpType.mult reverse0=False op1=AluOpType.bypass reverse1=False apply_transpose=False is_tensor_scalar_addr=False is_scalar_tensor_tensor=False is_tensor_tensor_scan=False negate_second_output=False  update:S[hx]++1 layer=timed_kernel
E   Prior READ AP: PhysicalAccessPattern(ap=[[12288, 128], [1, 128]], offset=7936, dtype=dt.bfloat16, dynamic_ap_info=None, memref='timed_kernel/t_down_105', memsetref='timed_kernel/t_down_105_set', shape_register=None, bass_ap=None)
E   Current WRITE AP: PhysicalAccessPattern(ap=[[4608, 128], [1, 192]], offset=192, dtype=dt.bfloat16, dynamic_ap_info=None, memref='timed_kernel/hx_137', memsetref='timed_kernel/hx_137_set', shape_register=None, bass_ap=None)
E   Shadow view of prior READ:933
E   Shadow view of current WRITE:1018
E   Prior Instruction Traceback:
E     File "test_sim_stack_tinyllama_hgrn_minicpm2.py", line 1161, in test_tile_stack_tinyllama_hgrn_minicpm2
E       _rtest()
E     File "test_sim_stack_tinyllama_hgrn_minicpm2.py", line 867, in test_tile_stack_tinyllama_hgrn_minicpm2
E       _ret = tile_stack_tinyllama_hgrn_minicpm2_kernel(tc, ins, outs)
E     File "src/main.py:20, in tile_stack_tinyllama_hgrn_minicpm2_kernel
E       schedule__layers(k, [x[:, :, :] for x in y0d], [x[:, :, :] for x in y1d])
E     File "src/schedule.py:117, in schedule__layers
E       nd, na = tinyllama_feed__down(k, c, nd, na, u, 16 * c)
E     File "src/tinyllama/feed.py:20, in tinyllama_feed__down
E       return common_ffn__down(k, nd, na, turns, len(tinyllama_config__HIDDEN), hid, weights, place, [(s.hid, u), common_stream__loaded(k, 5)], (s.sentr[0], sent))
E     File "src/common/ffn.py:55, in common_ffn__down
E       op = nc.tensor.matmul(ps[:, j, :], weights(i, block), hid(i), start=i == 0, stop=i == steps - 1, skip_group_check=True)
E   Current Instruction Traceback:
E     File "test_sim_stack_tinyllama_hgrn_minicpm2.py", line 1161, in test_tile_stack_tinyllama_hgrn_minicpm2
E       _rtest()
E     File "test_sim_stack_tinyllama_hgrn_minicpm2.py", line 867, in test_tile_stack_tinyllama_hgrn_minicpm2
E       _ret = tile_stack_tinyllama_hgrn_minicpm2_kernel(tc, ins, outs)
E     File "src/main.py:20, in tile_stack_tinyllama_hgrn_minicpm2_kernel
E       schedule__layers(k, [x[:, :, :] for x in y0d], [x[:, :, :] for x in y1d])
E     File "src/schedule.py:128, in schedule__layers
E       hgrn_gates__gain(k, c, common_exchange__view(k, 6 + c, 384), common_exchange__arrived(k, 6 + c))
E     File "src/hgrn/gates.py:16, in hgrn_gates__gain
E       nc.vector.tensor_scalar(out=m.hx[:, c, b, :], in0=x, scalar1=common_consts__column(k, "hgrn_g_a", b), scalar2=None, op0=hgrn_gates__ALU.mult).then_inc(s.hx, 1)
E   caused by RuntimeError: in instruction I-1830: OpDebugInfo(OpDebugInfoData { op_name: None, tensorizer_id: None, filename: Some("tile_stack_tinyllama_hgrn_minicpm2.py"), lineno: Some(505), bass_funcname: Some("hgrn_gates__gain"), kernel_name: Some("test_tile_stack_tinyllama_hgrn_minicpm2:timed_kernel"), 
1 failed
~~~

## Finding the cause

The check named DVE's hx write against PE's t_down read by fill q=7, as the overlap foretold. One open hazard was qblk at WT lying over x1, which close.py line 14 reads on DVE. Which engine and waits does enter.clear, called at schedule line 156 of the old source, give its writes in src/minicpm2/enter.py?

~~~text
$ cat -n src/minicpm2/enter.py | sed -n '1,60p'
1	from concourse import mybir
2	from src.common import exchange, fold
3	from src.common.arena import bank
4	from src.common.consts import VEC
5	from src.minicpm2.config import D, DEPTH, NB
6	ALU, ACTF = mybir.AluOpType, mybir.ActivationFunctionType
7	def clear(k):
8	    k.nc.gpsimd.memset(k.m.qblk[:], 0.0).then_inc(k.s.p3, 1)
9	    one = k.m.ident[0:24, 0:24].unsqueeze(2).to_broadcast([24, 24, 3])
10	    k.nc.gpsimd.tensor_copy(out=k.m.pick[:].rearrange("p (a g) -> p a g", g=3), in_=one).then_inc(k.s.p3, 1)
11	def run(k, nd, na, r):
12	    nc, m, s = k.nc, k.m, k.s
13	    v = nc.vector
14	    piece = 12 + r
15	    fold.fill(k, nd, exchange.view(k, piece, 288), exchange.arrived(k, piece))
16	    ps = fold.total(m, nd, 288)
17	    v.wait_ge(s.fD, nd + 1)
18	    if r == 0:
19	        v.wait_ge(s.xr, 16)
20	        x = m.x3
21	        own = m.xr[:].rearrange("p (a h) f -> p h a f", h=2)[:, 1]
22	        four = lambda y: y.rearrange("p (a f) -> p a f", a=4)
23	        v.tensor_tensor(out=four(x[:]), in0=four(ps), in1=own, op=ALU.add).then_inc(s.eD, 1)
24	    else:
25	        x = m.x4
26	        v.scalar_tensor_tensor(out=x[:], in0=ps, scalar=DEPTH, in1=m.x3[:], op0=ALU.mult, op1=ALU.add).then_inc(s.eD, 1)
27	    nc.scalar.wait_ge(s.eD, nd + 1)
28	    nc.scalar.activation(out=m.sq3[:], in_=x[:], func=ACTF.Square).then_inc(s.a3, 1)
29	    v.wait_ge(s.eD, nd + 1)
30	    at = VEC["minicpm2_g_m" if r else "minicpm2_g_a"][0]
31	    gain = m.vec[:, at : at + NB].unsqueeze(2).to_broadcast([128, NB, 24])
32	    blocks = lambda y: y[:].rearrange("p (b t) -> p b t", b=NB)
33	    v.tensor_tensor(out=blocks(m.h3), in0=blocks(x), in1=gain, op=ALU.mult).then_inc(s.m3, 1)
34	    ss = bank(m, 3 + na % 3)[0:24, 0:1]
35	    nc.tensor.wait_ge(s.a3, 1 + 3 * r)
36	    nc.tensor.wait_ge(s.eA, na - 2)
37	    for b in range(NB):
38	        op = nc.tensor.matmul(ss, m.sq3[:, 24 * b : 24 * b + 24], m.ones[:, 0:1], start=b == 0, stop=b == NB - 1)
39	    op.then_inc(s.fA, 1)
40	    nc.scalar.wait_ge(s.fA, na + 1)
41	    nc.scalar.activation(out=m.r3[:, 0:1], in_=ss, func=ACTF.Identity, scale=1.0 / D, bias=m.eps[0:24]).then_inc(s.eA, 1)
42	    nc.gpsimd.wait_ge(s.eA, na + 1)
43	    nc.gpsimd.tensor_tensor(out=m.r3[:, 1:2], in0=m.r3[:, 0:1], in1=m.half[0:24], op=ALU.pow).then_inc(s.p3, 1)
44	    if r == 0:
45	        nc.gpsimd.wait_ge(s.p3, 3)
46	        nc.gpsimd.tensor_scalar(out=m.r3[:, 2:3], in0=m.r3[:, 1:2], scalar1=0.125, scalar2=None, op0=ALU.mult).then_inc(s.p3, 1)
47	        return nd + 1, na + 1
48	    v.wait_ge(s.p3, 5)
49	    v.tensor_scalar(out=m.diag24[:], in0=m.identf[0:24, 0:24], scalar1=m.r3[:, 1:2], scalar2=None, op0=ALU.mult).then_inc(s.m3, 1)
50	    na += 1
51	    ps = bank(m, 3 + na % 3)[:, 0:24]
52	    nc.tensor.wait_ge(s.m3, 7)
53	    nc.tensor.wait_ge(s.eA, na - 2)
54	    nc.tensor.matmul(ps, m.onesf[0:24, :], m.diag24[:], start=True, stop=True).then_inc(s.fA, 1)
55	    nc.scalar.wait_ge(s.fA, na + 1)
56	    nc.scalar.activation(out=m.rb24[:, 0], in_=ps, func=ACTF.Copy).then_inc(s.eA, 1)
57	    return nd + 1, na + 1
~~~

enter.py lines 8-10: pool writes qblk and pick, after the schedule's pool waits for h_mix, past the x1 reader; that hazard is closed on the lines read. Line 19 waits on s.xr before DVE reads xr, which now lies over hx at RDT. Which line fills xr, on which engine, and is it remote?

~~~text
$ grep -rnE '\bxr\b|m\.x1\b|m\.junk|m\.xt\b|m\.hT\b|m\.rows2|m\.rope3|exchange\.rows|rows\.step' src
src/main.py:24:    nc.sync.dma_start(out=outs[2][:, :], in_=k.m.rows2[:])
src/minicpm2/feed.py:35:        v.tensor_copy(out=m.rows2[:, 128 * first : 128 * (first + n)], in_=pt).then_inc(s.eD, 1)
src/minicpm2/project.py:25:    rope.turn(k, m.new3[:, 0:4], m.qkv3[:, 0:4], m.trig3[:, 0], m.trig3[:, 1], m.rope3, s.rope, roped)
src/minicpm2/enter.py:19:        v.wait_ge(s.xr, 16)
src/minicpm2/enter.py:21:        own = m.xr[:].rearrange("p (a h) f -> p h a f", h=2)[:, 1]
src/schedule.py:113:            steps[11:11] = [sums(0, 192, 2, 3, 16), rows.step(k, 0, 512, ROWS0, lambda: (s.eD, y0[0]), 0, y0d[0], s.root0)]
src/schedule.py:136:            steps[5:5] = [rows.step(k, 1, 512, ROWS0, lambda: (s.eD, y0[1]), 0, y0d[1], s.root0)]
src/schedule.py:190:    nd = pipeline.run(nd, [merge.closed(k, 0, 15, 64, y1), rows.step(k, 0, 384, ROWS1, lambda: (s.eD, y1[0]), 16, y1d[0], s.root1)], 0)
src/schedule.py:194:    nd = pipeline.run(nd, [merge.closed(k, 1, 16, 64, y1), rows.step(k, 1, 384, ROWS1, lambda: (s.eD, y1[1]), 16, y1d[1], s.root1)], 0)
src/schedule.py:214:        (s.xr, 16),
src/common/arena.py:100:    "xr": (RDT, [128, 8, 72], F32),
src/common/rows.py:17:        exchange.rows(k, dram, m.txw[:, c, 0:n], arr, c)
src/common/sems.py:12:FRESH = ("xr", "root0", "root1")
src/tinyllama/mix.py:30:    nc.vector.tensor_copy(out=m.x1[:, :, 192 * c : 192 * c + 192], in_=ps).then_inc(s.eD, 1)
src/tinyllama/close.py:13:        x1 = m.x1[:, :, 192 * c : 192 * c + 192]
src/tinyllama/project.py:15:        op = nc.tensor.matmul(ps[:, 0:384], m.hT[:, b, t * 128 : t * 128 + 128], m.t_qkv[:, b, :], start=b == 0, stop=b == NB - 1)
src/tinyllama/plan.py:6:        k.nc.sync.dma_start(out=k.m.xt[:, t, :], in_=k.ins["tinyllama_x"][t * 128 : t * 128 + 128, :]).then_inc(k.s.xin[t], 16)
src/tinyllama/embed.py:18:        nc.scalar.activation(out=m.junk[:], in_=m.xt[:, t, :], func=ACTF.Square, accum_out=m.ss[:, t : t + 1]).then_inc(s.sq, 1)
src/tinyllama/embed.py:19:        x = m.xt[:, t, :].rearrange("q (p b) -> q b p", b=16)
src/tinyllama/embed.py:31:            out = m.hT[:, 8 * half : 8 * half + 8, t * 128 : t * 128 + 128]
src/hgrn/merge.py:52:    nc.gpsimd.remote_dma_broadcast_einops(m.xr[:], xs, s.xr, s.sentx, repeat="R p f -> S p R f")
~~~

merge.py line 52 broadcasts into xr of other cores, so the write over hx must follow those cores' gate matmuls; project.py line 15 reads hT on PE, before h_gates. What does src/hgrn/merge.py wait for before the broadcast?

~~~text
$ cat -n src/hgrn/merge.py | sed -n '1,54p'
1	from concourse import mybir
2	from src.common import exchange, fold
3	from src.common.consts import column
4	ALU, ACTF = mybir.AluOpType, mybir.ActivationFunctionType
5	def prepare(k, c):
6	    v, m, s = k.nc.vector, k.m, k.s
7	    v.wait_ge(s.raw[c], 16)
8	    for j in range(3):
9	        op = v.tensor_scalar(out=m.own2[:, c, j], in0=m.raw2[:, c, j], scalar1=column(k, "hgrn_b_o", j), scalar2=None, op0=ALU.add)
10	    op.then_inc(s.ownd, 1)
11	    v.wait_ge(s.ownd, 2 * c + 1)
12	    for j in range(3):
13	        op = v.tensor_scalar(out=m.own2g[:, c, j], in0=m.own2[:, c, j], scalar1=column(k, "hgrn_g_m", j), scalar2=None, op0=ALU.mult)
14	    op.then_inc(s.ownd, 1)
15	def mixed(k, c, piece, sent, summed, pay):
16	    nc, m, s = k.nc, k.m, k.s
17	    fill = lambda t: fold.fill(k, t, exchange.view(k, piece, 288), exchange.arrived(k, piece))
18	    def drain(t):
19	        ps = fold.total(m, t, 288).rearrange("p (j t) -> p j t", j=3)
20	        nc.vector.wait_ge(s.fD, t + 1)
21	        nc.vector.wait_ge(s.ownd, 2 * c + 2)
22	        nc.vector.wait_ge(s.sent[c], sent)
23	        for j in range(3):
24	            out = m.txp[:, c, 96 * j : 96 * j + 96]
25	            op = nc.vector.scalar_tensor_tensor(out=out, in0=ps[:, j], scalar=column(k, "hgrn_g_m", j), in1=m.own2g[:, c, j], op0=ALU.mult, op1=ALU.add)
26	        op.then_inc(s.pay, 1)
27	        nc.vector.tensor_tensor(out=m.x2[:, c], in0=ps, in1=m.own2[:, c], op=ALU.add).then_inc(s.eD, 1)
28	        nc.scalar.wait_ge(s.eD, t + 1)
29	        nc.scalar.wait_ge(s.fA, summed())
30	        nc.scalar.activation(out=m.sq[:, 0:288].rearrange("p (j t) -> p j t", j=3), in_=m.x2[:, c], func=ACTF.Square).then_inc(s.sqd, 1)
31	        nc.gpsimd.wait_ge(s.pay, pay + 1)
32	        exchange.gather(k, piece + 2, m.txp[:, c, 0:288], s.sent[c])
33	        exchange.let_go(k, piece)
34	    return fill, drain
35	def closed(k, c, piece, sent, mark):
36	    nc, m, s = k.nc, k.m, k.s
37	    def fill(t):
38	        mark[c] = t + 1
39	        fold.fill(k, t, exchange.view(k, piece, 288), exchange.arrived(k, piece))
40	    def drain(t):
41	        nc.vector.wait_ge(s.fD, t + 1)
42	        nc.vector.wait_ge(s.sent[c], sent)
43	        v = lambda x: x.rearrange("p (j t) -> p j t", j=3)
44	        nc.vector.tensor_tensor(out=v(m.txp[:, c, 0:288]), in0=v(fold.total(m, t, 288)), in1=m.x2[:, c], op=ALU.add).then_inc(s.eD, 1)
45	    return fill, drain
46	def residual(k, nd):
47	    nc, m, s = k.nc, k.m, k.s
48	    nc.scalar.wait_ge(s.eD, nd)
49	    nc.scalar.activation(out=m.xs[:], in_=m.x2[:, 1, :, 72:96], func=ACTF.Copy).then_inc(s.sqd, 1)
50	    nc.gpsimd.wait_ge(s.sqd, 7)
51	    xs = m.xs[:].rearrange("p j t -> p (j t)")
52	    nc.gpsimd.remote_dma_broadcast_einops(m.xr[:], xs, s.xr, s.sentx, repeat="R p f -> S p R f")
~~~

merge.py lines 17-33 and 46-52: residual follows the fold of piece 9, which every core scatters after its gate and h_mix work, so xr over hx is ordered by those lines. What remains from the message is the missing order of hx behind the second t_feed.down. Does one DVE wait on its last fA count cure it?

The detector names DVE's write of hx at element 192 (hx[:, 0, 1], gates.py line 16) against PE's read of t_down at element 7936 (3*2048 + 1792, block 14 of row block 3) in fill q=7 of the second t_feed.down. The change set hx to RDT = RD + 15360 in src/common/arena.py, inside t_down, instead of Y0. In src/common/ffn.py the odd fills go to ACT, so DVE has waited for fill q=6 at most, and then only for piece 6, which pool gathers before that down. Fill q=7 increments s.fA to na as its last act; no DVE instruction between down and gates.gain waits for it.

~~~diff
--- a/src/schedule.py
+++ b/src/schedule.py
@@ -124,6 +124,7 @@
     m_plan.values(k, (s.fA, na), exchange.arrived(k, 7))
     m_plan.o(k)
     gates.biases(k)
+    k.nc.vector.wait_ge(s.fA, na)
     for c in range(2):
         gates.gain(k, c, exchange.view(k, 6 + c, 384), exchange.arrived(k, 6 + c))
         h_plan.own(k, c, exchange.view(k, 6 + c, 384), exchange.arrived(k, 6 + c))
~~~

The race between hx and t_down should go away, since PE runs in order and s.fA at na follows every matmul of the second down; both columns of hx come later on DVE. The check likely passes; PSUM groups of the half matmuls were not read and remain the likeliest further failure.

~~~text
tile_stack_tinyllama_hgrn_minicpm2.py: 35 modules, 1506 lines
Relative error of output 0 in the simulator: 4.099e-03
Relative error of output 1 in the simulator: 5.728e-03
Relative error of output 2 in the simulator: 5.610e-03
1 passed
~~~

## Why

In src/common/arena.py the change moved hx from Y0 to RDT, inside t_down. In the second t_feed.down, src/common/ffn.py has DVE copy the even fills and ACT the odd ones, so DVE's last copy waits for fill q=6 while PE may still read t_down in fill q=7. DVE then writes hx in gates.gain behind piece 6, which pool gathers ahead of that down. The first run raised RaceCondition on this pair: hx at element 192, t_down at element 7936. With one DVE wait on s.fA at na added before gates.gain, the check passed.

In these runs the hx write raced where it shared bytes with t_down and DVE had waited for fill q=6 but not q=7; it held at Y0, apart from t_down, and inside t_down with that s.fA wait.

Read before the verdict: src/schedule.py:12-91, src/schedule.py:92-171, src/common/arena.py:1-76, src/hgrn/gates.py:1-76, src/common/ffn.py:8-76, src/common/exchange.py:1-30, src/tinyllama/close.py:1-30, lib/concourse/bass.py:1775-1834.
